# Will this change to a Trainium2 kernel pass its check?

The kernel runs 3 model parts in a row (sana, mpt1b, qwenmoe) on the 8 cores of one Trainium2 chip. It is written with Tile and Bass and kept as a source tree under src/, which a build step joins into one file. The check builds it, runs it in the instruction-level simulator with the race detector on, and compares the outputs with a reference. The source before the change passes.

## The change

~~~diff
--- a/src/mpt1b/norms.py
+++ b/src/mpt1b/norms.py
@@ -17,5 +17,5 @@
 def first(kn, s):
     return center(kn, "x3", s, kn["x3"][:, s, 0:COLS], 0)
 def second(kn, s):
-    return center(kn, "m_x2", s, kn["m_x2"][:, s, :], 1)
+    return center(kn, "m_x2", s, kn["m_x2", s][:], 1)
 
--- a/src/mpt1b/oproj.py
+++ b/src/mpt1b/oproj.py
@@ -3,12 +3,13 @@
 from src.common.matmul import accumulate
 from src.mpt1b.config import COLS, KT, SLOTS
 def prepare(kn):
-    kn.keep("m_x2", [P, SLOTS, COLS], F32)
+    for s in range(SLOTS):
+        kn.kept["m_x2", s] = kn.arena.tile("m_x2", [P, COLS], F32, part=s, at=4 * 280 * s)
 def project(kn, s):
     acc = kn.psum("acc", [P, COLS], F32)
     w = kn["mpt1b_o"]
     kn.kept["event", "m_o", s] = accumulate(kn, [kn["g0"][:, s, k, :] for k in range(KT)], [(acc[:], [w[k] for k in range(KT)])])
-    x2 = kn["m_x2"][:, s, :]
+    x2 = kn["m_x2", s][:]
     kn.nc.vector.tensor_tensor(out=x2, in0=kn["x3"][:, s, 0:COLS], in1=acc[:], op=ALU.add)
     norm.send_stats(kn, ("m_x2", s), x2)
 
--- a/src/mpt1b/out.py
+++ b/src/mpt1b/out.py
@@ -8,7 +8,7 @@
     for r in range(8):
         kn.nc.tensor.matmul(acc[:], lhsT=kn.const.ident[:], rhs=got[:, r, :], start=r == 0, stop=r == 7)
     y = kn.keep("y1", [P, COLS], BF16, slot=s)
-    kn.nc.vector.tensor_tensor(out=y[:], in0=kn["m_x2"][:, s, :], in1=acc[:], op=ALU.add)
+    kn.nc.vector.tensor_tensor(out=y[:], in0=kn["m_x2", s][:], in1=acc[:], op=ALU.add)
 def rows(kn, s):
     return kn["g1"][:, s, 0:16, :].rearrange("p k t -> p (k t)")
 def send_rows(kn):
--- a/src/mpt1b/plan.py
+++ b/src/mpt1b/plan.py
@@ -4,7 +4,7 @@
     "mpt_up": ("r1", 0, 1), "mpt_down": ("r2", 0, 1),
     "m_qk": ("b", 0, 2), "m_v": ("b", 2048, 1), "m_kt": ("b", 3584, 1), "m_qt": ("b", 5120, 3), "m_p": ("b", 6656, 4), "m_pt": ("b", 9728, 2),
     "m_hid": ("b", 0, 2), "m_hid_t": ("b", 4096, 2), "m_part": ("r4", 0, 2),
-    "m_x2": ("c", 0, 1), "y1": ("b", 9728, 3), "m_rows": ("c", 6720, 2), "m_cols": ("c", 7744, 5),
+    "m_x2": ("c", 0, 1), "y1": ("b", 9728, 3), "m_rows": ("kt", 4096, 2), "m_cols": ("kt", 5120, 5),
     "slope": ("con", 1952, 1), "slope_row": ("con", 1984, 1), "place": ("con", 2496, 1),
     "m_max": ("con", 3264, 4), "m_sum": ("con", 3392, 4), "m_rstd": ("con", 3520, 6), "gains": ("d", 1152, 1),
 }
--- a/src/qwenmoe/norm.py
+++ b/src/qwenmoe/norm.py
@@ -6,10 +6,10 @@
 def send_normal(kn):
     y = kn["y1", 0]
     norm.send_stats(kn, ("q_x", 0), y[:], TOKENS)
-    h = kn.tile("m_rows", [P, COLS], BF16)
+    h = kn.tile("q_rows", [P, COLS], BF16)
     kn.nc.vector.tensor_tensor(out=h[0:ROWS, :], in0=y[0:ROWS, :], in1=kn["gains"][0:ROWS, 2, :], op=ALU.mult)
     ps = transpose.blocks(kn, h[0:ROWS, :], 2, rows=ROWS, ways=2)
-    out = kn.tile("m_cols", [P, 2, SEQS], BF16)
+    out = kn.tile("q_cols", [P, 2, SEQS], BF16)
     kn.evac.copy(out[:], ps[:, :, TOKENS], "dve")
     send(kn, ("q_h", 0), kn["q_ht"], out, spread=16)
 def scale(kn):
--- a/src/qwenmoe/oproj.py
+++ b/src/qwenmoe/oproj.py
@@ -1,3 +1,4 @@
+from src.common import rank0
 from src.common.base import BF16, F32, P
 from src.common.matmul import accumulate
 from src.mpt1b.out import rows
@@ -11,8 +12,7 @@
         accumulate(kn, [mix[:, h, :] for h in range(HEADS)], [(acc[:], [w[h][:, c : c + CHUNK] for h in range(HEADS)])])
         kn.evac.copy(part[:, c : c + CHUNK], acc[:], ("dve", "act")[c // CHUNK % 2])
     got = received(kn)
-    kn.ex.send(("y2", 0), got, part, "R p c -> S (R p) c")
-    kn.ex.arrived(("y2", 0), [got])
+    rank0.send(kn, [(lambda r: got[SEQS * r : SEQS * (r + 1), :], part)], [got])
 def received(kn):
     return kn["g0"][:, 0, 0:16, :].rearrange("p k t -> p (k t)")
 def finish(kn):
--- a/src/qwenmoe/plan.py
+++ b/src/qwenmoe/plan.py
@@ -2,6 +2,6 @@
 PLACES = {
     "qwenmoe_q": ("r3", 0, 1), "qwenmoe_k": ("r3", ROWS, 1), "qwenmoe_v": ("r3", 2 * ROWS, 1), "q_wo": ("r1", 0, 1),
     "key_t": ("kt", 0, 1), "k_raw": ("a", 0, 4), "values": ("x", 0, 1), "q_ht": ("st", 2112, 1),
-    "q_bias": ("b", 8192, 1), "q_cos": ("d", 0, 1), "q_sin": ("d", 256, 1), "q_p": ("con", 1984, 1), "sum_tmp": ("con", 768, 1), "eye16": ("con", 768, 1),
+    "q_rows": ("c", 6720, 1), "q_cols": ("c", 7744, 1), "q_bias": ("b", 8192, 1), "q_cos": ("d", 0, 1), "q_sin": ("d", 256, 1), "q_p": ("con", 1984, 1), "sum_tmp": ("con", 768, 1), "eye16": ("con", 768, 1),
 }
 
--- a/src/sana/down.py
+++ b/src/sana/down.py
@@ -8,7 +8,7 @@
 def down(kn, s):
     acc = project(kn, "down", kn["g0"], kn["sana_wdown"], s, [HID_P] * (HID_KT - 1) + [HID_P + 1])
     x3 = kn["x3"][:, s, :]
-    kn.nc.vector.tensor_tensor(out=x3, in0=kn["res"][:, s, :], in1=acc[:], op=ALU.add)
+    kn.nc.vector.tensor_tensor(out=x3, in0=kn["res", s][:], in1=acc[:], op=ALU.add)
     if s < 3:
         norm.send_stats(kn, ("x3", s), x3[:, 0:256])
 def send_rows(kn):
--- a/src/sana/oproj.py
+++ b/src/sana/oproj.py
@@ -11,11 +11,12 @@
         out += [(x[:, 0:3, at], src[:, 1:4, :]), (x[:, 3, at], src[:, 0, :])]
     return [(x, out), (b, spread_own(kn, b, kn.ins["sana_b_o"]))]
 def residual(kn):
-    res = kn.keep("res", [P, 4, COLS], F32)
-    kn.nc.gpsimd.tensor_tensor(out=res[:], in0=kn["x_own"][:], in1=kn["b_o"][:].unsqueeze(1).to_broadcast([P, 4, COLS]), op=ALU.add)
+    for s in range(4):
+        res = kn.kept["res", s] = kn.arena.tile("res", [P, COLS], F32, part=s, at=4 * COLS * s)
+        kn.nc.gpsimd.tensor_tensor(out=res[:], in0=kn["x_own"][:, s, :], in1=kn["b_o"][:], op=ALU.add)
 def project_out(kn, s):
     acc = project(kn, "o", kn["g0"], kn["sana_wo"], s, [P] * KT)
-    x2 = kn["res"][:, s, :]
+    x2 = kn["res", s][:]
     kn.nc.vector.tensor_tensor(out=x2, in0=x2, in1=acc[:], op=ALU.add)
     norm.send_stats(kn, ("x2", s), x2)
 
--- a/src/sana/up.py
+++ b/src/sana/up.py
@@ -12,7 +12,7 @@
         out.append((t, spread_own(kn, t, kn.ins[f"sana_{key}"])))
     return out
 def second_norm(kn, s):
-    dve, x2 = kn.nc.vector, kn["res"][:, s, :]
+    dve, x2 = kn.nc.vector, kn["res", s][:]
     mv, r = norm.gathered(kn, ("x2", s)), kn.tile("rstd", [P, 1], F32)
     norm.rstd(kn, r[:], mv[:, 1:2], EPS)
     part, h = kn.tile("scaled", [P, COLS], F32), kn["rows"].next()
--- a/src/schedule.py
+++ b/src/schedule.py
@@ -34,11 +34,12 @@
     load(norms.gain_loads(kn) + attend.slope_loads(kn))
     qkv.keys_values(kn, (2, 3), [((2, 3), later, (("act", "dve"),))])
 def sana(kn):
-    kn.stream.load(mpt_loads.qkv(kn))
-    qs, mixes = {}, {}
+    drip = kn.stream.drip
+    kn.stream.later(mpt_loads.qkv(kn))
+    mixes = {}
     qkv.prepare_rows(kn)
     oproj.residual(kn)
-    qs[0] = qkv.queries(kn, 0)
+    qs = {0: qkv.queries(kn, 0)}
     state.collect(kn)
     kn.const.sequences(kn)
     for s in range(1, 4):
@@ -48,28 +49,30 @@
         mixes[s - 1] = mix.mix(kn, s - 1, qkv.turn_queries(kn, qs[s - 1]))
     mix.send_mix(kn, 2, mixes[2])
     mixes[3] = mix.mix(kn, 3, qkv.turn_queries(kn, qs[3]))
-    mix.send_mix(kn, 3, mixes[3])
-    for s in range(3):
+    for s in range(2):
         oproj.project_out(kn, s)
     up.send_normal(kn, 0, up.second_norm(kn, 0))
-    oproj.project_out(kn, 3)
+    oproj.project_out(kn, 2)
+    drip("o", 2)
     for s in range(1, 3):
         up.send_normal(kn, s, up.second_norm(kn, s))
     hs = {0: up.up(kn, 0), 1: up.up(kn, 1)}
+    drip("up", 0)
     up.send_hidden(kn, 0, hs[0])
-    up.send_normal(kn, 3, up.second_norm(kn, 3))
     hs[2] = up.up(kn, 2)
+    drip("up", 1)
     up.send_hidden(kn, 1, hs[1])
-    hs[3] = up.up(kn, 3)
     up.send_hidden(kn, 2, hs[2])
+    drip("up", 2)
     down.down(kn, 0)
     down.down(kn, 1)
-    up.send_hidden(kn, 3, hs[3])
+    drip("down", 0)
+    norms.send_normal(kn, "h1", 0, norms.first(kn, 0))
     down.down(kn, 2)
-    for s in range(2):
+    drip("down", 2)
+    for s in range(1, 3):
         norms.send_normal(kn, "h1", s, norms.first(kn, s))
-    down.down(kn, 3)
-    norms.send_normal(kn, "h1", 2, norms.first(kn, 2))
+    mix.send_mix(kn, 3, mixes[3])
 def mpt1b(kn):
     turn_keys = iter(zip(range(keys.CHUNKS), ("act", "dve") * 4))
     mpt_qkv.prepare(kn)
@@ -79,7 +82,6 @@
     kn.stream.load(mpt_loads.output(kn) + mpt_loads.up(kn))
     qk = {0: mpt_qkv.finish(kn, 0, accs[0])}
     attend.slope_rows(kn)
-    down.send_rows(kn)
     for s in range(3):
         if s < 2:
             accs[s + 1] = mpt_qkv.begin(kn, s + 1)
@@ -88,11 +90,18 @@
         if s < 2:
             qk[s + 1] = mpt_qkv.finish(kn, s + 1, accs[s + 1])
             attend.send_mix(kn, s, ps[s])
+        if s == 0:
+            oproj.project_out(kn, 3)
+        if s == 1:
+            up.send_normal(kn, 3, up.second_norm(kn, 3))
     mpt_oproj.project(kn, 0)
     attend.send_mix(kn, 2, ps[2])
+    hidden = up.up(kn, 3)
     for s in range(1, 3):
         mpt_oproj.project(kn, s)
-    for s in range(3):
+    norms.send_normal(kn, "m_h2", 0, norms.second(kn, 0))
+    up.send_hidden(kn, 3, hidden)
+    for s in range(1, 3):
         norms.send_normal(kn, "m_h2", s, norms.second(kn, s))
     hs = {0: mpt_mlp.up(kn, 0)}
     kn.stream.hold("m_up", 0, 0)
@@ -100,6 +109,8 @@
     kn.stream.load(keys.load(kn, i) for i in range(4))
     kn.stream.load(q_loads.small(kn))
     kn.stream.load(q_loads.qkv(kn))
+    down.down(kn, 3)
+    down.send_rows(kn)
     hs[1] = mpt_mlp.up(kn, 1)
     mpt_mlp.turn_hidden(kn, 0, hs[0])
     mpt_mlp.down(kn, 0)
@@ -125,13 +136,13 @@
     q_attend.new_score(kn)
     mpt_mlp.down(kn, 2)
     q_qkv.masked(kn)
+    out.reduce(kn, 1)
     scores = q_attend.scores(kn)
     q_attend.softmax(kn, scores)
-    out.reduce(kn, 1)
     out.reduce(kn, 2)
     q_attend.values(kn)
+    out.send_rows(kn)
     q_oproj.project(kn)
-    out.send_rows(kn)
     for s in range(3):
         out.store(kn, s)
     q_oproj.finish(kn)
~~~

## Review

The diff reorders calls in src/schedule.py and moves the fourth sana chunk's output projection, up and down into the mpt1b phase, and down.send_rows to a later place. This look reads src/schedule.py, lines 1 to 80: where do the calls for the fourth sana chunk stand?

~~~text
$ cat -n src/schedule.py | sed -n '1,80p'
1	from src.common import vectors
2	from src.mpt1b import attend, norms, out
3	from src.mpt1b import loads as mpt_loads
4	from src.mpt1b import mlp as mpt_mlp
5	from src.mpt1b import oproj as mpt_oproj
6	from src.mpt1b import qkv as mpt_qkv
7	from src.qwenmoe import attend as q_attend
8	from src.qwenmoe import keys
9	from src.qwenmoe import loads as q_loads
10	from src.qwenmoe import norm as q_norm
11	from src.qwenmoe import oproj as q_oproj
12	from src.qwenmoe import qkv as q_qkv
13	from src.sana import down, ln1, loads, mix, oproj, qkv, state, up
14	def head(kn):
15	    load = kn.stream.load
16	    load([ln1.load(kn, 0), ln1.vector_loads(kn), ln1.load(kn, 1)], kn.nc.scalar)
17	    load(loads.heads(kn, "kv", (0, 4, 8, 12, 17)))
18	    load([ln1.load(kn, 2), ln1.load(kn, 3)])
19	    load(loads.heads(kn, "q", (0, 8, 17)))
20	    xs = [ln1.normal(kn, s) for s in range(2)]
21	    vectors.turn(kn, "ln1_vec", kn["vec_rows"])
22	    for prepare in (ln1.bias_rows, qkv.prepare):
23	        prepare(kn)
24	    later = []
25	    between = [lambda: later.append(ln1.normal(kn, 2)), lambda: later.append(ln1.normal(kn, 3))]
26	    qkv.keys_values(kn, (0, 1), [((0, 1), xs, (("act", "dve"), ("act",)))], between)
27	    load(oproj.residual_loads(kn))
28	    load(loads.output(kn))
29	    load(up.vector_loads(kn))
30	    load(loads.up(kn))
31	    load(loads.down(kn))
32	    for prepare in (state.prepare, mix.prepare, down.prepare, keys.prepare, attend.prepare, kn.const.attention):
33	        prepare(kn)
34	    load(norms.gain_loads(kn) + attend.slope_loads(kn))
35	    qkv.keys_values(kn, (2, 3), [((2, 3), later, (("act", "dve"),))])
36	def sana(kn):
37	    kn.stream.load(mpt_loads.qkv(kn))
38	    qs, mixes = {}, {}
39	    qkv.prepare_rows(kn)
40	    oproj.residual(kn)
41	    qs[0] = qkv.queries(kn, 0)
42	    state.collect(kn)
43	    kn.const.sequences(kn)
44	    for s in range(1, 4):
45	        qs[s] = qkv.queries(kn, s)
46	        if s > 1:
47	            mix.send_mix(kn, s - 2, mixes[s - 2])
48	        mixes[s - 1] = mix.mix(kn, s - 1, qkv.turn_queries(kn, qs[s - 1]))
49	    mix.send_mix(kn, 2, mixes[2])
50	    mixes[3] = mix.mix(kn, 3, qkv.turn_queries(kn, qs[3]))
51	    mix.send_mix(kn, 3, mixes[3])
52	    for s in range(3):
53	        oproj.project_out(kn, s)
54	    up.send_normal(kn, 0, up.second_norm(kn, 0))
55	    oproj.project_out(kn, 3)
56	    for s in range(1, 3):
57	        up.send_normal(kn, s, up.second_norm(kn, s))
58	    hs = {0: up.up(kn, 0), 1: up.up(kn, 1)}
59	    up.send_hidden(kn, 0, hs[0])
60	    up.send_normal(kn, 3, up.second_norm(kn, 3))
61	    hs[2] = up.up(kn, 2)
62	    up.send_hidden(kn, 1, hs[1])
63	    hs[3] = up.up(kn, 3)
64	    up.send_hidden(kn, 2, hs[2])
65	    down.down(kn, 0)
66	    down.down(kn, 1)
67	    up.send_hidden(kn, 3, hs[3])
68	    down.down(kn, 2)
69	    for s in range(2):
70	        norms.send_normal(kn, "h1", s, norms.first(kn, s))
71	    down.down(kn, 3)
72	    norms.send_normal(kn, "h1", 2, norms.first(kn, 2))
73	def mpt1b(kn):
74	    turn_keys = iter(zip(range(keys.CHUNKS), ("act", "dve") * 4))
75	    mpt_qkv.prepare(kn)
76	    mpt_oproj.prepare(kn)
77	    accs, ps = {0: mpt_qkv.begin(kn, 0)}, {}
78	    kn.stream.hold("m_begin", 0)
79	    kn.stream.load(mpt_loads.output(kn) + mpt_loads.up(kn))
80	    qk = {0: mpt_qkv.finish(kn, 0, accs[0])}
~~~

Those lines showed sana finishing chunk 3 (project_out, up, down at 55, 63, 71) before mpt1b starts at 73, and two mpt weight loads at lines 37 and 79. This look reads the rest of src/schedule.py, from the third hunk's anchors: which keys, output and send_rows calls follow at the sites where chunk 3, send_rows and out.reduce are moved?

~~~text
$ cat -n src/schedule.py | sed -n '80,159p'
80	    qk = {0: mpt_qkv.finish(kn, 0, accs[0])}
81	    attend.slope_rows(kn)
82	    down.send_rows(kn)
83	    for s in range(3):
84	        if s < 2:
85	            accs[s + 1] = mpt_qkv.begin(kn, s + 1)
86	        mpt_qkv.turn_qk(kn, s, qk[s])
87	        ps[s] = [attend.scores(kn, s, h) for h in range(2)]
88	        if s < 2:
89	            qk[s + 1] = mpt_qkv.finish(kn, s + 1, accs[s + 1])
90	            attend.send_mix(kn, s, ps[s])
91	    mpt_oproj.project(kn, 0)
92	    attend.send_mix(kn, 2, ps[2])
93	    for s in range(1, 3):
94	        mpt_oproj.project(kn, s)
95	    for s in range(3):
96	        norms.send_normal(kn, "m_h2", s, norms.second(kn, s))
97	    hs = {0: mpt_mlp.up(kn, 0)}
98	    kn.stream.hold("m_up", 0, 0)
99	    kn.stream.load(mpt_loads.down(kn))
100	    kn.stream.load(keys.load(kn, i) for i in range(4))
101	    kn.stream.load(q_loads.small(kn))
102	    kn.stream.load(q_loads.qkv(kn))
103	    hs[1] = mpt_mlp.up(kn, 1)
104	    mpt_mlp.turn_hidden(kn, 0, hs[0])
105	    mpt_mlp.down(kn, 0)
106	    mpt_mlp.turn_hidden(kn, 1, hs[1])
107	    for _ in range(4):
108	        keys.turn(kn, *next(turn_keys))
109	    kn.stream.load(keys.load(kn, i) for i in range(4, 8))
110	    mpt_mlp.down(kn, 1)
111	    for s in range(4):
112	        down.store(kn, s)
113	    kn.stream.load(q_loads.values(kn))
114	    out.reduce(kn, 0)
115	    q_norm.send_normal(kn)
116	    hidden = mpt_mlp.up(kn, 2)
117	    for _ in range(4):
118	        keys.turn(kn, *next(turn_keys))
119	    return hidden
120	def last(kn, hidden):
121	    kn.stream.load(q_loads.output(kn))
122	    q_qkv.project(kn)
123	    mpt_mlp.turn_hidden(kn, 2, hidden)
124	    q_qkv.rotate(kn)
125	    q_attend.new_score(kn)
126	    mpt_mlp.down(kn, 2)
127	    q_qkv.masked(kn)
128	    scores = q_attend.scores(kn)
129	    q_attend.softmax(kn, scores)
130	    out.reduce(kn, 1)
131	    out.reduce(kn, 2)
132	    q_attend.values(kn)
133	    q_oproj.project(kn)
134	    out.send_rows(kn)
135	    for s in range(3):
136	        out.store(kn, s)
137	    q_oproj.finish(kn)
138	def run(kn):
139	    with kn.tc.manual_schedule():
140	        head(kn)
141	        sana(kn)
142	        last(kn, mpt1b(kn))
143	        kn.ex.settle()
~~~

Those lines showed keys.load queued at 100 while the change puts down.down(kn, 3) after 102; the diff's plan.py prints k_raw in region a. Hazards so far: k_raw, q_rows, m_rows or res bytes shared, y2's lost wait, shared exchange counts. The diff calls kn.keep and kn.arena.tile: how does src/memory.py place named tiles?

~~~text
$ cat -n src/memory.py | sed -n '1,70p'
1	from src.mpt1b.plan import PLACES as MPT1B
2	from src.qwenmoe.plan import PLACES as QWENMOE
3	from src.sana.plan import PLACES as SANA
4	REGIONS = {
5	    "g0": 20480,
6	    "g1": 20480,
7	    "x": 17920,
8	    "kt": 16384,
9	    "st": 2624,
10	    "r1": 32768,
11	    "r2": 32768,
12	    "r3": 24576,
13	    "r4": 8192,
14	    "con": 3712,
15	    "a": 8192,
16	    "b": 11264,
17	    "c": 10560,
18	    "d": 2688,
19	}
20	COMMON = {
21	    "g0": ("g0", 0, 1), "g1": ("g1", 0, 1), "x": ("x", 0, 1), "stats": ("st", 0, 1),
22	    "ident": ("con", 0, 1), "block": ("con", 256, 1), "causal": ("con", 512, 1),
23	    "vec_rows": ("con", 768, 1), "ln1_vec": ("con", 1024, 1), "ln_stats": ("con", 1184, 2),
24	    "sum16": ("con", 1440, 1), "odd16": ("con", 1472, 1), "ones": ("con", 1504, 1), "half": ("con", 1536, 1),
25	    "stat_out": ("con", 1568, 6), "mean_var": ("con", 1760, 4), "rstd": ("con", 1888, 2),
26	}
27	PLACES = COMMON | SANA | MPT1B | QWENMOE
28	BANKS = {"acc": (0, 4), "tp": (4, 2), "aux": (6, 2)}
~~~

The earlier lines of src/schedule.py did not show where tiles live, and the diff's two plan.py hunks name regions a, b, c, d, kt, con, st, x, r1 to r4. This look lists the PLACES entries over src: which other names share the bytes of regions c and kt that the change puts to new use?

~~~text
$ grep -rnE '\("(a|b|c|d|kt|st|x|con|r[0-9]|g[0-9]?)", [0-9A-Z +*]+, [0-9]+\)|REGIONS' src
src/mpt1b/plan.py:3:    "mpt1b_q": ("r3", 0, 1), "mpt1b_k": ("r3", ROWS, 1), "mpt1b_v": ("r3", 2 * ROWS, 1), "mpt1b_o": ("r4", 0, 1),
src/mpt1b/plan.py:4:    "mpt_up": ("r1", 0, 1), "mpt_down": ("r2", 0, 1),
src/mpt1b/plan.py:5:    "m_qk": ("b", 0, 2), "m_v": ("b", 2048, 1), "m_kt": ("b", 3584, 1), "m_qt": ("b", 5120, 3), "m_p": ("b", 6656, 4), "m_pt": ("b", 9728, 2),
src/mpt1b/plan.py:6:    "m_hid": ("b", 0, 2), "m_hid_t": ("b", 4096, 2), "m_part": ("r4", 0, 2),
src/mpt1b/plan.py:7:    "m_x2": ("c", 0, 1), "y1": ("b", 9728, 3), "m_rows": ("c", 6720, 2), "m_cols": ("c", 7744, 5),
src/mpt1b/plan.py:8:    "slope": ("con", 1952, 1), "slope_row": ("con", 1984, 1), "place": ("con", 2496, 1),
src/mpt1b/plan.py:9:    "m_max": ("con", 3264, 4), "m_sum": ("con", 3392, 4), "m_rstd": ("con", 3520, 6), "gains": ("d", 1152, 1),
src/main.py:19:        kn = Kernel(tc, ins, outs, Arena(tc, stack, memory.REGIONS, memory.PLACES, memory.BANKS))
src/qwenmoe/plan.py:3:    "qwenmoe_q": ("r3", 0, 1), "qwenmoe_k": ("r3", ROWS, 1), "qwenmoe_v": ("r3", 2 * ROWS, 1), "q_wo": ("r1", 0, 1),
src/qwenmoe/plan.py:4:    "key_t": ("kt", 0, 1), "k_raw": ("a", 0, 4), "values": ("x", 0, 1), "q_ht": ("st", 2112, 1),
src/qwenmoe/plan.py:5:    "q_bias": ("b", 8192, 1), "q_cos": ("d", 0, 1), "q_sin": ("d", 256, 1), "q_p": ("con", 1984, 1), "sum_tmp": ("con", 768, 1), "eye16": ("con", 768, 1),
src/sana/plan.py:4:    "sana_wk": ("r1", 0, 1), "sana_wv": ("r1", QKV, 1), "sana_wq": ("r1", 2 * QKV, 1),
src/sana/plan.py:5:    "sana_wo": ("r2", 0, 1), "sana_wup": ("r2", W, 1), "sana_wdown": ("r2", 2 * W, 1),
src/sana/plan.py:6:    "sana_k": ("b", 0, 1), "sana_v": ("b", 2304, 1), "cols": ("b", 0, 5),
src/sana/plan.py:7:    "sana_qt": ("b", 5120, 2), "state": ("b", 6656, 1), "key_sum": ("b", 7424, 1), "den": ("b", 7456, 2), "scaled": ("b", 7520, 1),
src/sana/plan.py:8:    "xn": ("c", 0, 2), "res": ("c", 0, 1), "x3": ("c", 4480, 1),
src/sana/plan.py:9:    "rows0": ("c", 6720, 1), "rows1": ("c", 7488, 1), "rows2": ("c", 8256, 1), "rows3": ("c", 9024, 1), "rows4": ("c", 9792, 1),
src/sana/plan.py:10:    "by_core": ("b", 8640, 1), "keep_last": ("b", 8672, 1), "sana_g_m": ("d", 0, 1), "sana_b_m": ("d", 576, 1), "x_own": ("kt", 0, 1), "b_o": ("kt", 2240, 1),
src/memory.py:4:REGIONS = {
src/memory.py:21:    "g0": ("g0", 0, 1), "g1": ("g1", 0, 1), "x": ("x", 0, 1), "stats": ("st", 0, 1),
src/memory.py:22:    "ident": ("con", 0, 1), "block": ("con", 256, 1), "causal": ("con", 512, 1),
src/memory.py:23:    "vec_rows": ("con", 768, 1), "ln1_vec": ("con", 1024, 1), "ln_stats": ("con", 1184, 2),
src/memory.py:24:    "sum16": ("con", 1440, 1), "odd16": ("con", 1472, 1), "ones": ("con", 1504, 1), "half": ("con", 1536, 1),
src/memory.py:25:    "stat_out": ("con", 1568, 6), "mean_var": ("con", 1760, 4), "rstd": ("con", 1888, 2),
~~~

The grep showed sana_wdown at r2 offset 2*W and mpt_down at r2 offset 0, with m_rows and m_cols moving into region kt, where key_t, x_own and b_o are placed too. Line 19 of src/main.py builds the Arena, and the diff calls kept, drip, hold and later. Where are Arena.tile, the stream, rank0 and received defined, and what size does W have?

~~~text
$ grep -rnE '^class |def (tile|keep|drip|hold|later|load|send|arrived|received|prepare|settle|turn|send_rows|store|__getitem__)\b|^ *W\b.*=|^SLOTS|^COLS|^CHUNKS|^QKV|import W\b|"q?y2"|\.hold\(' src
src/mpt1b/config.py:4:COLS = HEADS * E
src/mpt1b/config.py:6:SLOTS = 3
src/mpt1b/mlp.py:31:def received(kn, s):
src/mpt1b/attend.py:10:def prepare(kn):
src/mpt1b/qkv.py:5:def prepare(kn):
src/mpt1b/out.py:14:def send_rows(kn):
src/mpt1b/out.py:17:def store(kn, s):
src/mpt1b/oproj.py:5:def prepare(kn):
src/qwenmoe/config.py:5:COLS = HEADS * E
src/qwenmoe/oproj.py:14:    kn.ex.send(("y2", 0), got, part, "R p c -> S (R p) c")
src/qwenmoe/oproj.py:15:    kn.ex.arrived(("y2", 0), [got])
src/qwenmoe/oproj.py:16:def received(kn):
src/qwenmoe/keys.py:6:def prepare(kn):
src/qwenmoe/keys.py:8:def load(kn, i):
src/qwenmoe/keys.py:12:def turn(kn, i, engine):
src/sana/down.py:5:def prepare(kn):
src/sana/down.py:14:def send_rows(kn):
src/sana/down.py:21:def store(kn, s):
src/sana/mix.py:25:def prepare(kn):
src/sana/config.py:3:SLOTS = (128, 256, 384, 0)
src/sana/config.py:7:COLS = 280
src/sana/state.py:3:def prepare(kn):
src/sana/plan.py:1:W = 280 * 18 * 2
src/sana/plan.py:2:QKV = 288 * 18 * 2
src/sana/qkv.py:7:def prepare(kn):
src/sana/ln1.py:6:CHUNKS = tuple(range(k, min(k + 4, KT)) for k in range(0, KT, 4))
src/sana/ln1.py:7:def load(kn, s):
src/sana/ln1.py:27:def turn(kn, chunk, slots, xs, engines):
src/schedule.py:78:    kn.stream.hold("m_begin", 0)
src/schedule.py:98:    kn.stream.hold("m_up", 0, 0)
src/common/rank0.py:8:def send(kn, parts, buffers):
src/common/arena.py:4:class Arena:
src/common/arena.py:12:    def tile(self, name, shape, dtype, part=None, at=0):
src/common/stream.py:8:class Stream:
src/common/stream.py:13:    def load(self, pieces, queue=None):
src/common/stream.py:25:    def hold(self, *event):
src/common/stream.py:27:    def later(self, pieces):
src/common/stream.py:29:    def drip(self, *event, count=1):
src/common/stream.py:32:            self.hold(*event)
src/common/stream.py:34:class Weights:
(57 lines in all)
~~~

The grep of PLACES showed key_t owning kt from offset 0 and k_raw owning a, both of the keys module, which schedule.py line 32 prepares in head and line 100 loads. This look reads src/qwenmoe/keys.py: when is key_t allocated and written relative to the m_rows and m_cols tiles now placed at kt 4096 and 5120?

~~~text
$ cat -n src/qwenmoe/keys.py | sed -n '1,45p'
1	from src.common.base import BF16, P
2	from src.common.stream import piece
3	from src.qwenmoe.config import E
4	STEP, CHUNKS = 8, 8
5	QUARTER = STEP * CHUNKS
6	def prepare(kn):
7	    kn.keep("key_t", [P, P, QUARTER], BF16)
8	def load(kn, i):
9	    raw = kn.keep("k_raw", [P, STEP, E], BF16, slot=i)
10	    keys = kn.ins["qwenmoe_k_past"][:, :, :, :].rearrange("b h (q j) e -> (b h q) j e", j=QUARTER)
11	    return piece(raw, (raw[:], keys[:, i * STEP : (i + 1) * STEP, :]))
12	def turn(kn, i, engine):
13	    raw, ps = kn["k_raw", i], kn.psum("tp", [P, STEP, P], BF16)
14	    for j in range(STEP):
15	        kn.nc.tensor.transpose(out=ps[:, j, :], in_=raw[:, j, :], identity=kn.const.ident[:])
16	    kn.evac.copy(kn["key_t"][:, :, i * STEP : (i + 1) * STEP], ps[:].rearrange("e j p -> e p j"), engine)
17	def of(kn, pair):
18	    return kn["key_t"][:, 4 * pair : 4 * pair + 4, :].rearrange("e q j -> e (q j)")
~~~

keys.py lines 6-7 keep key_t as [P, P, 64] BF16, 128*64*2 = 16384 bytes, all of kt, and schedule.py line 32 prepares it in head before m_rows and m_cols exist; line 16 writes it through that handle. The grep pointed to Arena.tile at src/common/arena.py:12: what happens when a later name takes bytes of a live tile?

~~~text
$ cat -n src/common/arena.py | sed -n '1,60p'
1	import concourse.bass as bass
2	from src.common.base import width
3	BANK = 2048
4	class Arena:
5	    def __init__(self, tc, stack, regions, places, banks):
6	        self.start, at = {}, 0
7	        for name, size in regions.items():
8	            self.start[name], at = (at, size), at + size
9	        self.places, self.banks = places, banks
10	        self.sbuf = stack.enter_context(tc.sbuf_pool(name="arena", bufs=1))
11	        self.bank = stack.enter_context(tc.tile_pool(name="banks", bufs=1, space=bass.MemoryType.PSUM))
12	    def tile(self, name, shape, dtype, part=None, at=0):
13	        region, offset, bufs = self.places[name]
14	        start, size = self.start[region]
15	        slot = -(-width(shape, dtype) // 32) * 32
16	        assert offset + at + bufs * slot <= size, f"{name}: {offset + at} + {bufs} x {slot} bytes in {region} of {size}"
17	        tag = name if part is None else f"{name}_{part}"
18	        return self.sbuf.tile(shape, dtype, name=tag, tag=tag, bufs=bufs, offset=start + offset + at)
19	    def psum(self, tag, shape, dtype):
20	        first, bufs = self.banks[tag]
21	        assert width(shape, dtype) <= BANK, f"{tag}: {shape} is more than a bank"
22	        return self.bank.tile(shape, dtype, name=tag, tag=tag, bufs=bufs, offset=first * BANK)
~~~

The grep listed the stream at src/common/stream.py:8 with load, hold, later and drip, and the diff turns the mpt1b weight load of schedule.py line 37 into later plus drips. This look reads that file: what queue order do load, hold and drip give?

~~~text
$ cat -n src/common/stream.py | sed -n '1,60p'
1	from src.common.base import BF16, P
2	from src.common.order import hold
3	RING = 12
4	DESCRIPTOR = 1024
5	def cut(src):
6	    run = 2 * src.shape[-1]
7	    return {"max_dma_last_dim": DESCRIPTOR} if run > DESCRIPTOR and run % DESCRIPTOR == 0 else {}
8	class Stream:
9	    def __init__(self, kn):
10	        self.kn, self.tc, self.nc, self.turn = kn, kn.tc, kn.nc, 0
11	        self.waiting = []
12	        self.ring = [kn.tc.alloc_semaphore(f"stream{i}") for i in range(RING)]
13	    def load(self, pieces, queue=None):
14	        queue = queue or self.nc.sync
15	        pieces = list(pieces)
16	        for at in range(0, len(pieces), RING):
17	            group = pieces[at : at + RING]
18	            sems = [self.ring[(self.turn + i) % RING] for i in range(len(group))]
19	            self.turn += len(group)
20	            done = {(sem, 16 * len(loads)): [tile] for sem, (tile, loads) in zip(sems, group)}
21	            with self.tc.tile_critical(done=done):
22	                for sem, (_, loads) in zip(sems, group):
23	                    for dst, src in loads:
24	                        queue.dma_start(out=dst, in_=src, **cut(src)).then_inc(sem, 16)
25	    def hold(self, *event):
26	        hold(self.kn, self.nc.sync, self.kn[("event", *event)], "loads keep clear of the exchange")
27	    def later(self, pieces):
28	        self.waiting += pieces
29	    def drip(self, *event, count=1):
30	        now, self.waiting = self.waiting[:count], self.waiting[count:]
31	        if now:
32	            self.hold(*event)
33	            self.load(now)
34	class Weights:
35	    def __init__(self, kn, name, cuts, columns):
36	        self.cuts, self.tiles = list(zip(cuts, cuts[1:])), []
37	        for i, (a, b) in enumerate(self.cuts):
38	            self.tiles.append(kn.arena.tile(name, [P, b - a, columns], BF16, part=i, at=a * columns * 2))
39	        kn.kept[name] = self
40	    def __getitem__(self, k):
41	        return next(t[:, k - a, :] for (a, b), t in zip(self.cuts, self.tiles) if a <= k < b)
42	    def pieces(self, loads):
43	        return [(t, list(loads(a, b, t))) for (a, b), t in zip(self.cuts, self.tiles)]
44	def piece(tile, *loads):
45	    return tile, list(loads)
~~~

The diff replaces kn.ex.send and kn.ex.arrived for y2 by rank0.send, and the grep located rank0.send at src/common/rank0.py:8. The lines so far did not show its semaphore or ordering. This look reads that file: how does it count arrivals, and how is the receiving buffer cleared for writing?

~~~text
$ cat -n src/common/rank0.py | sed -n '1,60p'
1	from functools import reduce
2	from concourse import mybir
3	from concourse.replica_groups import get_cc_xor_peer_info
4	from src.common.base import CORES
5	ARMS = 128
6	def engines(chip):
7	    return reduce(lambda m, r: m & get_cc_xor_peer_info(chip + r, r).peer_dma_mask, range(CORES), 0xFFFF)
8	def send(kn, parts, buffers):
9	    ex = kn.ex
10	    landed = ex.free.pop(0)
11	    for arm in kn.tc.SwitchCoreId([mybir.EngineType.Pool], n=ARMS):
12	        rank = arm.logical % CORES
13	        peer, mask = get_cc_xor_peer_info(arm.logical, rank), engines(arm.logical - rank)
14	        for dst, src in parts:
15	            ex.cc.remote_dma(
16	                dst(rank), src, remote_sem=landed, local_sem=ex.direct,
17	                pid=peer.peer_pid, routing_id=peer.peer_routing_id, dma_engine_mask=mask,
18	            )
19	        sent = len(parts) * mask.bit_count()
20	        ex.cc.wait_inc(ex.direct, sent, acquire_for_writing=[src for _, src in parts], block_collective=True)
21	        if rank == 0:
22	            ex.cc.wait_inc(landed, CORES * sent, acquire=buffers)
~~~

arena.py 12-18 hands fixed offsets to one sbuf_pool and those lines hold no alias rule. rank0.py 10-22 pops a free semaphore and awaits arrival where rank == 0. Drip holds, then loads, when pieces still wait. Since key_t is kept before m_rows, m_cols, and sana_wdown is read after mpt_down is placed, the rule decides: do the docs say who waits when sbuf_pool tiles overlap?

~~~text
$ grep -rnE 'sbuf_pool|[Oo]verlap.*(tile|pool|slot|offset)|offset=|manual_schedule|released? (when|after|at|by)|stale|DeadTile|is released' docs
(library or docs, not printed)
~~~

The docs answered in programming-models/02-tile.md line 48 that offset tiles may overlap and a first write waits on tiles written earlier; its ending was cut. So key_t's first write, at schedule.py line 108, must wait for m_rows and m_cols. rank0.py line 9 uses kn.ex; its likely file is src/common/exchange.py: when does a send let go of its source, and what does ex.free hold?

~~~text
$ cat -n src/common/exchange.py | sed -n '1,70p'
1	from collections import deque
2	from src.common.base import GROUPS
3	DEPTH = 4
4	class Exchange:
5	    def __init__(self, kn, stack, sets, shared):
6	        self.cc = stack.enter_context(kn.tc.collective(replica_groups=GROUPS, sems=sets + DEPTH + 1, shared_outs=shared))
7	        self.free, self.ring = list(self.cc.sems[DEPTH + 1 :]), deque(self.cc.sems[:DEPTH])
8	        self.direct = self.cc.sems[DEPTH]
9	        self.sets, self.leaving = {}, deque()
10	        self.sent = kn.nc.gpsimd.remote_dma_broadcast_local_sem_inc
11	    def open(self, key):
12	        self.settle(DEPTH - 1)
13	        one = self.sets[key] = {"landed": self.free.pop(0), "left": self.ring[0], "due": 0, "sources": []}
14	        self.ring.rotate(-1)
15	        self.leaving.append(one)
16	        return one
17	    def send(self, key, dst, src, pattern, sizes=None, spread="repeat"):
18	        one = self.sets.get(key) or self.open(key)
19	        one["due"] += self.cc.remote_dma_broadcast_einops(
20	            dst, src, remote_sem=one["landed"], local_sem=one["left"], sizes=sizes, **{spread: pattern}
21	        )
22	        one["sources"].append(src)
23	    def arrived(self, key, buffers):
24	        self.cc.wait_inc(self.sets[key]["landed"], self.sets[key]["due"], acquire=buffers)
25	    def settle(self, leave=0):
26	        while len(self.leaving) > leave:
27	            one = self.leaving.popleft()
28	            n = self.sent * len(one["sources"])
29	            self.cc.wait_inc(one["left"], n, acquire_for_writing=one["sources"], block_collective=True)
~~~

exchange.py answered: lines 11-16 and 25-29 leave a send's source unsettled until a fourth later open, while ex.free at line 7 holds the remaining semaphores. If m_h2 slot 2 is unsettled at line 108, key_t's first write needs a later Pool wait. Over all of src, which calls open exchange keys, and how many stand between that send and keys.turn?

~~~text
$ grep -rnE 'ex\.(send|open|settle)\(|rank0\.send\(|(^|[^._a-z])send\(kn, |"m_cols"|\("cols"|def (up|down|turn_hidden|send_rows|send_normal|send_cols|send)\(|sets=|, sets|Exchange\(' src
src/mpt1b/mlp.py:6:def up(kn, s):
src/mpt1b/mlp.py:14:def turn_hidden(kn, s, h):
src/mpt1b/mlp.py:19:def down(kn, s):
src/mpt1b/mlp.py:22:        kn.ex.settle(2)
src/mpt1b/mlp.py:29:    kn.ex.send(("part", s), got, part[:].rearrange("p (r c) -> p r c", c=COLS), "R p S c -> S p R c", spread="rearrange")
src/mpt1b/plan.py:7:    "m_x2": ("c", 0, 1), "y1": ("b", 9728, 3), "m_rows": ("c", 6720, 2), "m_cols": ("c", 7744, 5),
src/mpt1b/loads.py:13:def up(kn, step=2):
src/mpt1b/loads.py:16:def down(kn):
src/mpt1b/attend.py:38:    mix = kn.tile("m_cols", [P, HEADS, P], BF16)
src/mpt1b/attend.py:40:    send(kn, ("m_mix", s), kn["g0"][:, s], mix)
src/mpt1b/out.py:14:def send_rows(kn):
src/mpt1b/out.py:16:    rank0.send(kn, parts, [rows(kn, s) for s in range(SLOTS)])
src/mpt1b/norms.py:15:def send_normal(kn, key, s, h):
src/mpt1b/norms.py:16:    send(kn, (key, s), kn["g1"][:, s], turn(kn, h, "m_cols", 2, "act", ways=2), spread=16)
src/main.py:27:        kn.ex = Exchange(kn, stack, SETS, [kn[t][:] for t in ("g0", "g1", "stats", "q_ht", ("x", 0), ("x", 1), ("x", 2), ("x", 3))])
src/qwenmoe/norm.py:6:def send_normal(kn):
src/qwenmoe/norm.py:12:    out = kn.tile("m_cols", [P, 2, SEQS], BF16)
src/qwenmoe/norm.py:14:    send(kn, ("q_h", 0), kn["q_ht"], out, spread=16)
src/qwenmoe/oproj.py:14:    kn.ex.send(("y2", 0), got, part, "R p c -> S (R p) c")
src/sana/down.py:8:def down(kn, s):
src/sana/down.py:14:def send_rows(kn):
src/sana/down.py:20:    rank0.send(kn, parts, [kn["x", s][:] for s in range(4)])
src/sana/mix.py:24:    send(kn, ("mix", s), kn["g0"][:, s], turn(kn, rows[:, 0:HW], "cols", 3, "act", ways=3), spread=16)
src/sana/up.py:22:def send_normal(kn, s, h):
src/sana/up.py:23:    send(kn, ("h2", s), kn["g1"][:, s], turn(kn, h, "cols", 3, "act", ways=2), tail=TAIL, spread=16)
src/sana/up.py:24:def up(kn, s):
src/sana/up.py:30:    send(kn, ("hid", s), kn["g0"][:, s], turn(kn, h[:, 0:COLS], "cols", 4, "dve", ways=4), spread=HID_P // 8)
src/sana/loads.py:17:def up(kn, cuts=(0, 8, 16, KT)):
src/sana/loads.py:25:def down(kn, cuts=(0, 10, HID_KT)):
src/schedule.py:143:        kn.ex.settle()
src/common/norm.py:7:    kn.ex.send(key, dst, st[rows, :], "R p c -> S p R c")
src/common/rank0.py:8:def send(kn, parts, buffers):
src/common/columns.py:6:def send(kn, key, dst, cols, tail=0, spread=0):
src/common/columns.py:11:        kn.ex.send(key, done[0], cols[:, 0:blocks, :], SPREAD, sizes={"q": spread})
src/common/columns.py:14:        kn.ex.send(key, done[0], cols[:, 0:blocks, :], MAIN)
src/common/columns.py:17:        kn.ex.send(key, done[1], cols[0:tail, blocks, :], TAIL, sizes={"a": 2})
src/common/exchange.py:5:    def __init__(self, kn, stack, sets, shared):
src/common/exchange.py:17:    def send(self, key, dst, src, pattern, sizes=None, spread="repeat"):
~~~

The grep answered: src/mpt1b/norms.py:16 sends m_cols through exchange keys, and between m_h2 slot 2 and keys.turn the listed opening site reached is part 0 at src/mpt1b/mlp.py:29; the settle(2) at mlp.py:22 still leaves two sends. down.send_rows uses rank0.send, which neither opens nor settles. Does the check stop on this wait?

## Verdict

1. plan.py moves m_rows and m_cols from c to kt 4096 and 5120. key_t (keys.py 6-7) is 128*64*2 = 16384 bytes, all of kt (memory.py:8). Before, m_cols shared nothing with key_t.
2. By 02-tile.md line 48 the first write of a tile waits for tiles written earlier on its bytes. key_t's is keys.turn (keys.py:16, schedule.py:108), after the m_h2 sends of m_cols (norms.py:16).
3. An exchange source is let go by settle (exchange.py 25-29). A new key leaves 3 pending (line 12). The changed order is m_h2 0, hid 3, m_h2 1, m_h2 2, part 0, then keys.turn. down(3) sends no stats; send_rows uses rank0.send. Even a settle(2) just before part 0 opens would leave m_h2 1 and m_h2 2 pending.
4. Heaviest risk: the evac copies to key_t on act and dve wait for a later Pool settle. m_h2 2 likely settles only near q_norm.send_normal, behind sends whose data likely come from act and dve work after those copies. That is a cycle: deadlock.
5. mpt_down is loaded at line 99 before down(3) reads sana_wdown in r2. By the same rule the load likely just waits; open, lighter.
6. y2: one free semaphore is popped before (exchange.py:13) and now (rank0.py:10), so that count holds. Whether peers' g0 is clear stays open.
7. Six drips against the unread number of mpt1b qkv pieces, and readers of y2 off rank 0, stay open.

Forecast: deadlock.

## The check

~~~text
tile_stack_sana_mpt1b_qwenmoe.py: 49 modules, 1250 lines
E   concourse.bass_interp.DeadlockException: Deadlock detected!
E   Tile key_t_467 (needed by I-3218, InstTensorCopy from src/common/evac.py:13) is waiting for a slot of tag 'key_t' (without tag= or offset=, a tile's tag is its name) of pool 'arena' (bufs=1); live tiles on the bytes of that tag's free slots: m_cols_1780, m_cols_1795.
E   Tile tp_3229 (needed by I-3230, InstMatmult from src/qwenmoe/keys.py:15) is waiting for a slot of tag 'tp' (without tag= or offset=, a tile's tag is its name) of pool 'banks' (bufs=2); all of that tag's slots are held by tp_3209, tp_3219.
E   Tile k_raw_3251 (needed by I-4707, InstRemoteWaitInc from src/common/stream.py:21) is waiting for a slot of tag 'k_raw' (without tag= or offset=, a tile's tag is its name) of pool 'arena' (bufs=4); all of that tag's slots are held by k_raw_1866, k_raw_1867, k_raw_3249, k_raw_3250.
E   If the tiles on a line above must be live at the same time, raise bufs= for their tag or give some of them another tag.
E   If tiles on the same bytes must be live at the same time, give one of them other bytes, for example with offset= or a larger ring window.
Core 0 deadlocked waiting for tile slot key_t_467 (space=SB, bytes=2097152, tag=Some("key_t_arena_95")) in I-3218
Core 0 deadlocked waiting for tile slot tp_3229 (space=PSUM, bytes=262144, tag=Some("tp_banks_98")) in I-3230
Core 0 deadlocked waiting for tile slot key_t_467 (space=SB, bytes=2097152, tag=Some("key_t_arena_95")) in I-3228
Core 0 deadlocked waiting for tile slot k_raw_3251 (space=SB, bytes=262144, tag=Some("k_raw_arena_95")) in I-4707
(cores stuck: [0]; every core's waits and its program are in check.log)
1 failed
~~~

## Finding the cause

The check answered with a deadlock at the build: key_t_467 waits on live m_cols_1780 and m_cols_1795, tp and k_raw queue behind it. The earlier grep pointed to a settle(2) at src/mpt1b/mlp.py:22 inside down. Under which condition does it run, and what source does the part send hold?

~~~text
$ cat -n src/mpt1b/mlp.py | sed -n '1,45p'
1	from src.common import transpose
2	from src.common.base import ACTF, BF16, F32, P
3	from src.common.matmul import accumulate
4	from src.mpt1b.config import COLS, D, KT, UP
5	HALF = 512
6	def up(kn, s):
7	    halves = [kn.psum("acc", [P, HALF], F32) for _ in range(2)]
8	    w, h, r = kn["mpt_up"], kn.tile("m_hid", [P, UP], BF16), kn["m_rstd", ("m_x2", s)][:]
9	    lhs = [kn["g1"][:, s, k, :] for k in range(KT)]
10	    for i, a in enumerate(halves):
11	        kn.kept["event", "m_up", s, i] = accumulate(kn, lhs, [(a[:], [w[k][:, i * HALF : (i + 1) * HALF] for k in range(KT)])])
12	        kn.nc.scalar.activation(out=h[:, i * HALF : (i + 1) * HALF], in_=a[:], func=ACTF.Gelu_apprx_tanh, scale=r)
13	    return h
14	def turn_hidden(kn, s, h):
15	    ps = transpose.blocks(kn, h, UP // P)
16	    ht = kn.keep("m_hid_t", [P, UP // P, P], BF16, slot=s)
17	    for i, e in enumerate(("dve", "act")):
18	        kn.evac.copy(ht[:, 4 * i : 4 * i + 4, :], ps[:, 4 * i : 4 * i + 4, :], e)
19	def down(kn, s):
20	    w, ht = kn["mpt_down"], kn["m_hid_t", s]
21	    if s == 2:
22	        kn.ex.settle(2)
23	    part = kn.tile("m_part", [P, D], BF16)
24	    for c in range(0, D, HALF):
25	        acc = kn.psum("acc", [P, HALF], F32)
26	        accumulate(kn, [ht[:, k, :] for k in range(UP // P)], [(acc[:], [w[k][:, c : c + HALF] for k in range(UP // P)])])
27	        kn.evac.copy(part[:, c : c + HALF], acc[:], ("dve", "act")[c // HALF % 2])
28	    got = received(kn, s)
29	    kn.ex.send(("part", s), got, part[:].rearrange("p (r c) -> p r c", c=COLS), "R p S c -> S p R c", spread="rearrange")
30	    kn.ex.arrived(("part", s), [got])
31	def received(kn, s):
32	    return kn["g0"][:, s, 0:16, :].rearrange("p (r c) t -> p r (c t)", c=2)
~~~

The message's two m_cols numbers were not tied to schedule lines by the output so far. This look searches check.log for those tiles, key_t and the Pool's waits: what does the Pool engine itself wait for?

~~~text
$ grep -rnE 'm_cols_1780|m_cols_1795|key_t_467|Pool.*(wait|stuck|next)|exchange.py:29' check.log
208:Core 0, ins I-3332, InstRemoteWaitInc from src/common/exchange.py:29 deadlocked waiting for instruction I-3306, InstRemoteWaitInc from src/common/exchange.py:24 to start in instruction I-3332
210:Core 0, ins I-3333, InstRemoteDMABroadcastHostgenTriggerAnt from src/common/exchange.py:19 deadlocked waiting for instruction I-3332, InstRemoteWaitInc from src/common/exchange.py:29 to start in instruction I-3333
224:Core 0, ins I-3342, InstRemoteWaitInc from src/common/exchange.py:29 deadlocked waiting for instruction I-3334, InstRemoteWaitInc from src/common/exchange.py:24 to start in instruction I-3342
226:Core 0, ins I-3343, InstRemoteDMABroadcastHostgenTriggerAnt from src/common/exchange.py:19 deadlocked waiting for instruction I-3342, InstRemoteWaitInc from src/common/exchange.py:29 to start in instruction I-3343
834:Core 0, ins I-3510, InstRemoteWaitInc from src/common/exchange.py:29 deadlocked waiting for instruction I-3344, InstRemoteWaitInc from src/common/exchange.py:24 to start in instruction I-3510
835:Core 0, ins I-3510, InstRemoteWaitInc from src/common/exchange.py:29 deadlocked waiting for instruction I-3486, InstTensorTensor from src/common/norm.py:15 to start in instruction I-3510
836:Core 0, ins I-3511, InstRemoteWaitInc from src/common/exchange.py:29 deadlocked waiting for instruction I-3293, InstTensorCopy from src/common/evac.py:14 to complete in instruction I-3511
837:Core 0, ins I-3511, InstRemoteWaitInc from src/common/exchange.py:29 deadlocked waiting for instruction I-3273, InstTensorCopy from src/common/evac.py:14 to complete in instruction I-3511
838:Core 0, ins I-3511, InstRemoteWaitInc from src/common/exchange.py:29 deadlocked waiting for instruction I-3303, InstTensorCopy from src/common/evac.py:13 to complete in instruction I-3511
839:Core 0, ins I-3511, InstRemoteWaitInc from src/common/exchange.py:29 deadlocked waiting for instruction I-3283, InstTensorCopy from src/common/evac.py:13 to complete in instruction I-3511
840:Core 0, ins I-3511, InstRemoteWaitInc from src/common/exchange.py:29 deadlocked waiting for instruction I-3510, InstRemoteWaitInc from src/common/exchange.py:29 to start in instruction I-3511
957:Core 0, ins I-3553, InstRemoteDMABroadcastHostgenTriggerAnt from src/common/exchange.py:19 deadlocked waiting for instruction I-3511, InstRemoteWaitInc from src/common/exchange.py:29 to start in instruction I-3553
3459:Core 0, ins I-4542, InstRemoteWaitInc from src/common/exchange.py:29 deadlocked waiting for instruction I-3331, InstBNStats from src/common/norm.py:4 to complete in instruction I-4542
3460:Core 0, ins I-4542, InstRemoteWaitInc from src/common/exchange.py:29 deadlocked waiting for instruction I-4358, InstRemoteWaitInc from src/common/rank0.py:20 to start in instruction I-4542
3461:Core 0, ins I-4542, InstRemoteWaitInc from src/common/exchange.py:29 deadlocked waiting for instruction I-4421, InstRemoteWaitInc from src/common/rank0.py:20 to start in instruction I-4542
[cut]
~~~

The output did not show the changed order of src/schedule.py itself. This look reads the changed lines around the first keys.turn loop: which calls stand between the last m_h2 send and that loop?

~~~text
$ cat -n src/schedule.py | sed -n '76,150p'
76	def mpt1b(kn):
77	    turn_keys = iter(zip(range(keys.CHUNKS), ("act", "dve") * 4))
78	    mpt_qkv.prepare(kn)
79	    mpt_oproj.prepare(kn)
80	    accs, ps = {0: mpt_qkv.begin(kn, 0)}, {}
81	    kn.stream.hold("m_begin", 0)
82	    kn.stream.load(mpt_loads.output(kn) + mpt_loads.up(kn))
83	    qk = {0: mpt_qkv.finish(kn, 0, accs[0])}
84	    attend.slope_rows(kn)
85	    for s in range(3):
86	        if s < 2:
87	            accs[s + 1] = mpt_qkv.begin(kn, s + 1)
88	        mpt_qkv.turn_qk(kn, s, qk[s])
89	        ps[s] = [attend.scores(kn, s, h) for h in range(2)]
90	        if s < 2:
91	            qk[s + 1] = mpt_qkv.finish(kn, s + 1, accs[s + 1])
92	            attend.send_mix(kn, s, ps[s])
93	        if s == 0:
94	            oproj.project_out(kn, 3)
95	        if s == 1:
96	            up.send_normal(kn, 3, up.second_norm(kn, 3))
97	    mpt_oproj.project(kn, 0)
98	    attend.send_mix(kn, 2, ps[2])
99	    hidden = up.up(kn, 3)
100	    for s in range(1, 3):
101	        mpt_oproj.project(kn, s)
102	    norms.send_normal(kn, "m_h2", 0, norms.second(kn, 0))
103	    up.send_hidden(kn, 3, hidden)
104	    for s in range(1, 3):
105	        norms.send_normal(kn, "m_h2", s, norms.second(kn, s))
106	    hs = {0: mpt_mlp.up(kn, 0)}
107	    kn.stream.hold("m_up", 0, 0)
108	    kn.stream.load(mpt_loads.down(kn))
109	    kn.stream.load(keys.load(kn, i) for i in range(4))
110	    kn.stream.load(q_loads.small(kn))
111	    kn.stream.load(q_loads.qkv(kn))
112	    down.down(kn, 3)
113	    down.send_rows(kn)
114	    hs[1] = mpt_mlp.up(kn, 1)
115	    mpt_mlp.turn_hidden(kn, 0, hs[0])
116	    mpt_mlp.down(kn, 0)
117	    mpt_mlp.turn_hidden(kn, 1, hs[1])
118	    for _ in range(4):
119	        keys.turn(kn, *next(turn_keys))
120	    kn.stream.load(keys.load(kn, i) for i in range(4, 8))
121	    mpt_mlp.down(kn, 1)
122	    for s in range(4):
123	        down.store(kn, s)
124	    kn.stream.load(q_loads.values(kn))
125	    out.reduce(kn, 0)
126	    q_norm.send_normal(kn)
127	    hidden = mpt_mlp.up(kn, 2)
128	    for _ in range(4):
129	        keys.turn(kn, *next(turn_keys))
130	    return hidden
131	def last(kn, hidden):
132	    kn.stream.load(q_loads.output(kn))
133	    q_qkv.project(kn)
134	    mpt_mlp.turn_hidden(kn, 2, hidden)
135	    q_qkv.rotate(kn)
136	    q_attend.new_score(kn)
137	    mpt_mlp.down(kn, 2)
138	    q_qkv.masked(kn)
139	    out.reduce(kn, 1)
140	    scores = q_attend.scores(kn)
141	    q_attend.softmax(kn, scores)
142	    out.reduce(kn, 2)
143	    q_attend.values(kn)
144	    out.send_rows(kn)
145	    q_oproj.project(kn)
146	    for s in range(3):
147	        out.store(kn, s)
148	    q_oproj.finish(kn)
149	def run(kn):
150	    with kn.tc.manual_schedule():
~~~

mlp.py lines 21-22 showed the settle(2) runs when s == 2, so down(0) skips it and settles only down to three, by opening part 0 (exchange.py 12). check.log showed exchange.py:29 waits stuck in later instructions. The listing showed schedule.py line 117 stands directly before the turn loop. Does settling all but part 0 there let key_t take its bytes?

The message says key_t_467 waits for bytes of m_cols_1780 and m_cols_1795. plan.py now places m_cols at kt 5120, inside key_t's 16384 bytes; this line of the change set it off. Before the turn loop at schedule.py 118 the sends open as m_h2 0, hid 3, m_h2 1, m_h2 2, part 0. Opening part 0 settles down to three (exchange.py 12), so hid 3, m_h2 1 and m_h2 2 stay pending with part 0; mlp.py 21-22 settles for s == 2. The two m_cols tiles, likely those of m_h2 1 and m_h2 2, are let go by Pool waits written after the loop; these stand behind sends that need act and dve work queued behind the key_t copies. Each side waits for the other.

~~~diff
--- a/src/schedule.py
+++ b/src/schedule.py
@@ -115,6 +115,7 @@
     mpt_mlp.turn_hidden(kn, 0, hs[0])
     mpt_mlp.down(kn, 0)
     mpt_mlp.turn_hidden(kn, 1, hs[1])
+    kn.ex.settle(1)
     for _ in range(4):
         keys.turn(kn, *next(turn_keys))
     kn.stream.load(keys.load(kn, i) for i in range(4, 8))
~~~

The build should get past key_t: settle(1) awaits hid 3, m_h2 1 and m_h2 2 before the first key_t copy and leaves part 0 pending. The kernel then likely passes; y2 through rank0.send and the six drips remain unproven.

~~~text
tile_stack_sana_mpt1b_qwenmoe.py: 49 modules, 1251 lines
Relative error of output 0 in the simulator: 1.369e+00
Relative error of output 1 in the simulator: 4.009e-03
Relative error of output 2 in the simulator: 4.916e-03
E   AssertionError: relative error 1.369045e+00 > 2e-2 in output 0
E   assert 1.3690446275574402 < 0.02
1 failed
~~~

The run answered: key_t no longer blocks, outputs 1 and 2 agree, and output 0 has relative error 1.369. The diff moves mix.send_mix(3) behind up and down calls, and second_norm prints kn["rows"].next(). Over src, where is that rows ring built and who takes from it or keeps an entry?

~~~text
$ grep -rnE '\brows\b.*next|"rows"|rows\{|class .*Rot|class .*Ring|def next|"x3"\]|kn\["x", s\]|kn\["x2"|def mix\(|def send_mix' src
src/mpt1b/attend.py:34:def send_mix(kn, s, ps):
src/mpt1b/norms.py:18:    return center(kn, "x3", s, kn["x3"][:, s, 0:COLS], 0)
src/mpt1b/oproj.py:13:    kn.nc.vector.tensor_tensor(out=x2, in0=kn["x3"][:, s, 0:COLS], in1=acc[:], op=ALU.add)
src/qwenmoe/scratch.py:8:    "part": ("g0", 0, (16, 2048), BF16), "rows": ("g1", 0, (16, 2048), BF16),
src/qwenmoe/oproj.py:19:    got, x, y = received(kn), rows(kn, 0), scratch.view(kn, "rows")
src/sana/down.py:10:    x3 = kn["x3"][:, s, :]
src/sana/down.py:17:        x, x3 = kn["x", s], kn["x3"][:, s, :]
src/sana/down.py:20:    rank0.send(kn, parts, [kn["x", s][:] for s in range(4)])
src/sana/down.py:22:    kn.nc.sync.dma_start(out=kn.outs[0][SLOTS[s] : SLOTS[s] + P, :], in_=kn["x", s][:])
src/sana/mix.py:6:def mix(kn, s, qt):
src/sana/mix.py:18:    out = kn["rows"].next()
src/sana/mix.py:23:def send_mix(kn, s, rows):
src/sana/up.py:18:    part, h = kn.tile("scaled", [P, COLS], F32), kn["rows"].next()
src/sana/up.py:26:    h = kn["rows"].next()
src/sana/qkv.py:11:    kn.kept["rows"] = Padded(kn, "rows", COLS, 5)
src/sana/qkv.py:35:    q = kn["rows"].next()
src/sana/ln1.py:8:    t = kn["x", s]
src/sana/ln1.py:18:    nc, x = kn.nc, kn["x", s]
src/common/rows.py:14:    def next(self):
~~~

Output 0 is likely sana's, since down.store stores rows for four slots. The lines so far did not show how mix.mix builds mixes[3], whose sending the diff delays to the end of sana. This look reads src/sana/mix.py: in which tile does the mix wait until send_mix turns it?

~~~text
$ cat -n src/sana/mix.py | sed -n '1,35p'
1	import concourse.bass as bass
2	from src.common.base import ALU, CORES, F32, P
3	from src.common.columns import send, turn
4	from src.common.stream import piece
5	from src.sana.config import DEN_EPS, E, HEADS, HW, TWICE
6	def mix(kn, s, qt):
7	    nc = kn.nc
8	    ps = kn.psum("aux", [P, HW + 16], F32)
9	    den = ps[:, HW : HW + HEADS]
10	    for g, n in enumerate((4, 4, 1)):
11	        q, at = qt[0 : n * E, g, :], 4 * g
12	        nc.tensor.matmul(ps[:, at * E : (at + n) * E], lhsT=q, rhs=kn["state"][0 : n * E, g, 0 : n * E], start=True, stop=True)
13	        nc.tensor.matmul(den[:, at : at + n], lhsT=q, rhs=kn["key_sum"][0 : n * E, g, 0:n], start=True, stop=True)
14	    inv = kn.tile("den", [P, HEADS], F32)
15	    nc.vector.tensor_scalar(out=inv[:], in0=den, scalar1=DEN_EPS, scalar2=None, op0=ALU.add)
16	    nc.vector.reciprocal(out=inv[:], in_=inv[:])
17	    nc.vector.tensor_tensor(out=inv[:, HEADS - 1 :], in0=inv[:, HEADS - 1 :], in1=kn["keep_last"][:], op=ALU.mult)
18	    out = kn["rows"].next()
19	    num = ps[:, 0:HW].rearrange("p (h e) -> p h e", e=E)
20	    by = inv[:].unsqueeze(2).to_broadcast([P, HEADS, E])
21	    nc.vector.tensor_tensor(out=out[:, 0:HW].rearrange("p (h e) -> p h e", e=E), in0=num, in1=by, op=ALU.mult)
22	    return out
23	def send_mix(kn, s, rows):
24	    send(kn, ("mix", s), kn["g0"][:, s], turn(kn, rows[:, 0:HW], "cols", 3, "act", ways=3), spread=16)
25	def prepare(kn):
26	    nc, by_core = kn.nc, kn.tile("by_core", [P, CORES], F32)
27	    nc.gpsimd.memset(by_core[:], 1.0)
28	    for r in TWICE:
29	        nc.gpsimd.memset(by_core[:, r : r + 1], 0.0)
30	    keep = kn.keep("keep_last", [P, 1], F32)
31	    kn.stream.load([piece(keep, (keep[:], by_core[:, bass.ds(kn.pid, 1)]))])
~~~

The diff moves second_norm and up of slot 3 into mpt1b, and the grep pointed to up.py lines 22-30 for their sends. This look reads src/sana/up.py: which rows, stats, gains and bias tiles do these two functions take?

~~~text
$ cat -n src/sana/up.py | sed -n '1,40p'
1	from src.common import norm
2	from src.common.base import ACTF, ALU, BF16, F32, P
3	from src.common.columns import send, turn
4	from src.common.rows import spread_own
5	from src.common.split import TAIL
6	from src.sana.config import COLS, EPS, HID_P
7	from src.sana.project import project
8	def vector_loads(kn):
9	    out = []
10	    for key in ("g_m", "b_m"):
11	        t = kn.keep(f"sana_{key}", [P, COLS], BF16)
12	        out.append((t, spread_own(kn, t, kn.ins[f"sana_{key}"])))
13	    return out
14	def second_norm(kn, s):
15	    dve, x2 = kn.nc.vector, kn["res", s][:]
16	    mv, r = norm.gathered(kn, ("x2", s)), kn.tile("rstd", [P, 1], F32)
17	    norm.rstd(kn, r[:], mv[:, 1:2], EPS)
18	    part, h = kn.tile("scaled", [P, COLS], F32), kn["rows"].next()
19	    dve.scalar_tensor_tensor(out=part[:], in0=x2, scalar=mv[:, 0:1], in1=kn["sana_g_m"][:], op0=ALU.subtract, op1=ALU.mult)
20	    dve.scalar_tensor_tensor(out=h[:, 0:COLS], in0=part[:], scalar=r[:], in1=kn["sana_b_m"][:], op0=ALU.mult, op1=ALU.add)
21	    return h
22	def send_normal(kn, s, h):
23	    send(kn, ("h2", s), kn["g1"][:, s], turn(kn, h, "cols", 3, "act", ways=2), tail=TAIL, spread=16)
24	def up(kn, s):
25	    acc = project(kn, "up", kn["g1"], kn["sana_wup"], s, [P] * 16 + [96, 97])
26	    h = kn["rows"].next()
27	    kn.nc.scalar.activation(out=h[:, 0:COLS], in_=acc[:], func=ACTF.Gelu_apprx_tanh)
28	    return h
29	def send_hidden(kn, s, h):
30	    send(kn, ("hid", s), kn["g0"][:, s], turn(kn, h[:, 0:COLS], "cols", 4, "dve", ways=4), spread=HID_P // 8)
~~~

The results answered: mix.py line 18 takes mixes[3] from kn["rows"].next(), qkv.py line 11 builds it as Padded with 5, and up.py lines 18 and 26 take from it too. The grep pointed to src/common/rows.py:14 for next. Does it rotate over fixed tiles without a fresh allocation, so that an old entry is simply overwritten?

~~~text
$ cat -n src/common/rows.py | sed -n '1,40p'
1	from src.common import split
2	from src.common.base import BF16, P
3	ROW = 3 * P
4	def spread(dst, src, partitions=P):
5	    return dst, src.partition_broadcast(partitions)
6	def spread_own(kn, dst, v):
7	    parts = ((slice(0, split.MAIN), split.main_cols(kn.pid)), (slice(split.MAIN, split.MAIN + split.TAIL), split.tail_cols(kn.pid)))
8	    return [spread(dst[:, at], v[cols]) for at, cols in parts]
9	class Padded:
10	    def __init__(self, kn, name, columns, count):
11	        self.tiles, self.turn = [kn.tile(f"{name}{i}", [P, ROW], BF16) for i in range(count)], 0
12	        for t in self.tiles:
13	            kn.nc.gpsimd.memset(t[:, columns:], 0.0)
14	    def next(self):
15	        self.turn += 1
16	        return self.tiles[(self.turn - 1) % len(self.tiles)]
~~~

The mix.py lines showed that mix takes its qt argument from the caller, and qkv.py line 35 takes a row of the same ring for queries. This look reads src/sana/qkv.py: what tile does turn_queries return, and would it stay whole if mix for slot 3 ran only just before its send?

~~~text
$ cat -n src/sana/qkv.py | sed -n '1,60p'
1	from src.common.base import BF16, F32, P
2	from src.common.columns import turn
3	from src.common.matmul import accumulate
4	from src.common.rows import Padded
5	from src.sana import ln1
6	from src.sana.config import COLS, HW, KT
7	def prepare(kn):
8	    kn.keep("sana_k", [P, 4, HW], BF16)
9	    kn.keep("sana_v", [P, 4, HW], BF16)
10	def prepare_rows(kn):
11	    kn.kept["rows"] = Padded(kn, "rows", COLS, 5)
12	def k_rows(k):
13	    return P if k < KT - 1 else 65
14	def operands(kn, s, ks):
15	    return [kn["g1"][0 : k_rows(k), s, k, :] for k in ks]
16	def weights(kn, name, ks):
17	    return [kn[f"sana_w{name}"][k][0 : k_rows(k)] for k in ks]
18	def keys_values(kn, slots, turns, between=()):
19	    accs = [[kn.psum("acc", [P, HW], F32) for _ in range(2)] for _ in slots]
20	    for i, ks in enumerate(ln1.CHUNKS):
21	        for c in (0, 1) if i == 0 else (i + 1,):
22	            for one, xs, engines in turns if c < len(ln1.CHUNKS) else ():
23	                ln1.turn(kn, ln1.CHUNKS[c], one, xs, engines[min(c // 2, len(engines) - 1)])
24	        for s, (pk, pv) in zip(slots, accs):
25	            outs = [(pk[:], weights(kn, "k", ks)), (pv[:], weights(kn, "v", ks))]
26	            accumulate(kn, operands(kn, s, ks), outs, first=i == 0, last=ks[-1] == KT - 1)
27	        for step in between[i : i + 1]:
28	            step()
29	    for s, (pk, pv) in zip(slots, accs):
30	        kn.evac.relu(kn["sana_k"][:, s, :], pk[:], "act")
31	        kn.evac.copy(kn["sana_v"][:, s, :], pv[:], "dve")
32	def queries(kn, s):
33	    pq, ks = kn.psum("acc", [P, HW], F32), range(KT)
34	    kn.kept["event", "q", s] = accumulate(kn, operands(kn, s, ks), [(pq[:], weights(kn, "q", ks))])
35	    q = kn["rows"].next()
36	    kn.evac.relu(q[:, 0:HW], pq[:], "act")
37	    return q
38	def turn_queries(kn, q):
39	    return turn(kn, q, "sana_qt", 3, "dve")
~~~

Neither result showed the order inside sana after the change. This look reads src/schedule.py lines 36 to 75: how many ring rows are taken between mixes[3] and send_mix for slot 3, and which of them comes round to its entry?

~~~text
$ cat -n src/schedule.py | sed -n '36,76p'
36	def sana(kn):
37	    drip = kn.stream.drip
38	    kn.stream.later(mpt_loads.qkv(kn))
39	    mixes = {}
40	    qkv.prepare_rows(kn)
41	    oproj.residual(kn)
42	    qs = {0: qkv.queries(kn, 0)}
43	    state.collect(kn)
44	    kn.const.sequences(kn)
45	    for s in range(1, 4):
46	        qs[s] = qkv.queries(kn, s)
47	        if s > 1:
48	            mix.send_mix(kn, s - 2, mixes[s - 2])
49	        mixes[s - 1] = mix.mix(kn, s - 1, qkv.turn_queries(kn, qs[s - 1]))
50	    mix.send_mix(kn, 2, mixes[2])
51	    mixes[3] = mix.mix(kn, 3, qkv.turn_queries(kn, qs[3]))
52	    for s in range(2):
53	        oproj.project_out(kn, s)
54	    up.send_normal(kn, 0, up.second_norm(kn, 0))
55	    oproj.project_out(kn, 2)
56	    drip("o", 2)
57	    for s in range(1, 3):
58	        up.send_normal(kn, s, up.second_norm(kn, s))
59	    hs = {0: up.up(kn, 0), 1: up.up(kn, 1)}
60	    drip("up", 0)
61	    up.send_hidden(kn, 0, hs[0])
62	    hs[2] = up.up(kn, 2)
63	    drip("up", 1)
64	    up.send_hidden(kn, 1, hs[1])
65	    up.send_hidden(kn, 2, hs[2])
66	    drip("up", 2)
67	    down.down(kn, 0)
68	    down.down(kn, 1)
69	    drip("down", 0)
70	    norms.send_normal(kn, "h1", 0, norms.first(kn, 0))
71	    down.down(kn, 2)
72	    drip("down", 2)
73	    for s in range(1, 3):
74	        norms.send_normal(kn, "h1", s, norms.first(kn, s))
75	    mix.send_mix(kn, 3, mixes[3])
76	def mpt1b(kn):
~~~

The lines answered: the five tiles of rows.py lines 9-16 rotate by turn modulo 5 and are overwritten in place, and schedule.py lines 51-75 take six entries after mixes[3], the fifth by up.up for slot 1. turn_queries returns a sana_qt tile, outside this ring. Does running mix 3 only at its send repair output 0?

Output 0 has relative error 1.369; outputs 1 and 2 agree. mix.mix for slot 3 (schedule.py line 51) writes its result into an entry of the five-tile ring (mix.py 18, rows.py 14-16). After it, entries are taken by second_norm 0, second_norm 1, second_norm 2, up 0 and up 1 in that order (lines 54, 58, 59). The fifth take returns mixes[3]'s own tile, and up 1 overwrites it through the activation at up.py 27. The change moved mix.send_mix(3) from directly after line 51 to line 75, so it turns a tile whose columns 0:280 up 1 has overwritten with its hidden rows. The tile is the same one, taken again; the run printed no deadlock and no race, but the comparison failed on output 0.

~~~diff
--- a/src/schedule.py
+++ b/src/schedule.py
@@ -48,7 +48,7 @@
             mix.send_mix(kn, s - 2, mixes[s - 2])
         mixes[s - 1] = mix.mix(kn, s - 1, qkv.turn_queries(kn, qs[s - 1]))
     mix.send_mix(kn, 2, mixes[2])
-    mixes[3] = mix.mix(kn, 3, qkv.turn_queries(kn, qs[3]))
+    turned = qkv.turn_queries(kn, qs[3])
     for s in range(2):
         oproj.project_out(kn, s)
     up.send_normal(kn, 0, up.second_norm(kn, 0))
@@ -72,7 +72,7 @@
     drip("down", 2)
     for s in range(1, 3):
         norms.send_normal(kn, "h1", s, norms.first(kn, s))
-    mix.send_mix(kn, 3, mixes[3])
+    mix.send_mix(kn, 3, mix.mix(kn, 3, turned))
 def mpt1b(kn):
     turn_keys = iter(zip(range(keys.CHUNKS), ("act", "dve") * 4))
     mpt_qkv.prepare(kn)
~~~

Output 0 should fall to a few thousandths: the mix row of slot 3 is taken from the ring directly before its send, while turned keeps its own sana_qt tile. Outputs 1 and 2 should keep their errors, and the kernel likely passes.

~~~text
tile_stack_sana_mpt1b_qwenmoe.py: 49 modules, 1251 lines
Relative error of output 0 in the simulator: 2.700e-03
Relative error of output 1 in the simulator: 4.009e-03
Relative error of output 2 in the simulator: 4.916e-03
1 passed
~~~

The fix was run again with one part left out at a time (lines of the changed kernel):
- src/schedule.py:51: needed; without it: E   NameError: name 'turned' is not defined
- src/schedule.py:75: needed; without it: E   KeyError: 3
- src/schedule.py:118: needed; without it: E   concourse.bass_interp.DeadlockException: Deadlock detected!

## Why

In src/mpt1b/plan.py m_cols moved to kt 5120, inside key_t's 16384 bytes. The build deadlocked: key_t_467 waited for m_cols_1780 and m_cols_1795, likely the sources of the m_h2 1 and m_h2 2 sends. Their settles stood after the first keys.turn loop, likely behind sends fed by copies queued after key_t's. Leaving out settle(1) at src/schedule.py:118 brought the deadlock back; no run moved m_cols back alone.

The first try, forecast as likely to pass, left output 0 at 1.369: mixes[3] lay in the five-tile rows ring, and up 1, the fifth later take, overwrote it before the delayed send_mix. Computing mix 3 at its send gave 2.700e-03.

In these runs the build failed with m_cols on key_t's bytes and sends of it unsettled before the key_t copies; it held with settle(1) before those copies.

Read before the verdict: src/schedule.py:1-80, src/schedule.py:80-159, src/memory.py:1-70, src/qwenmoe/keys.py:1-45, src/common/arena.py:1-60, src/common/stream.py:1-60, src/common/rank0.py:1-60, src/common/exchange.py:1-70.
